# Will this change to a Trainium2 kernel pass its check?

The kernel runs 3 model parts in a row (starcoder3, gmlpb, pe) on the 8 cores of one Trainium2 chip. It is written with Tile and Bass and kept as a source tree under src/, which a build step joins into one file. The check builds it, runs it in the instruction-level simulator with the race detector on, and compares the outputs with a reference. The source before the change passes.

## The change

~~~diff
--- a/src/gmlpb/layer.py
+++ b/src/gmlpb/layer.py
@@ -68,5 +68,5 @@
         rows.collect(k, 0, "gm_x")
         block(k, 1, lambda: k.mem["gm_x"][:], meet, lambda: k.rest.send(meet, range(1, 3)))
         pe_layer.early_loads(k, "repeated", "gm_zr11")
-    return low
+    low.write()
 
--- a/src/pe/attend.py
+++ b/src/pe/attend.py
@@ -8,6 +8,7 @@
 from src.pe.config import COLS, DIM, HEADS, P, TILES, TOKENS
 from src.pe.owned import scale
 OUT = BANKS["mixed"]
+EXTRA = 4
 def query_tile(k, t, head):
     m, dims, bank = k.mem, slice(DIM * head, DIM * head + DIM), OUT
     return Tile(
@@ -20,7 +21,7 @@
         bank=bank,
         last=head == HEADS - 1,
     )
-def run(k):
+def run(k, extra):
     m = k.mem
     weights, turned = Ring([f"pe_p{i}" for i in range(3)]), Ring([f"pe_pT{i}" for i in range(3)])
     att, banks = Attention(k, Ring(BANKS["scores"]), weights, turned, Ring(BANKS["turned"])), Ring(BANKS["beside"])
@@ -33,7 +34,10 @@
         if i == 2:
             scaled.append(scale(k, 0))
         t, one = divmod(i - HEADS - 2, HEADS)
-        others = [lambda mixed: idle(k, (5, 4, 3)[min(i, 2)], banks)]
+        if i >= EXTRA and extra:
+            others = [lambda mixed, one=extra.pop(0): one(banks)]
+        else:
+            others = [lambda mixed: idle(k, (5, 4, 3)[min(i, 2)], banks)]
         return ([lambda mixed: project(t, one, mixed)] if 0 <= t < TILES else []) + others
     def mixed_out(t):
         return m["pe_mix"][:, P * t : P * t + P], k.bank(OUT)[:, 0:P]
--- a/src/pe/layer.py
+++ b/src/pe/layer.py
@@ -18,7 +18,7 @@
     k.stream.hold([behind])
     k.stream.send(what[name]())
 def late_loads(k):
-    k.stream.hold(["pe_h1"])
+    k.stream.hold(["sc_high_recv4"])
     k.stream.send([loads.weights(k, "down"), loads.weights(k, "up")])
 def send_parts(k, meet, pieces):
     for t, j in pieces:
@@ -26,7 +26,7 @@
 def gather(k, meet, name):
     for half in range(2):
         meet.gather_turned(k.mem[f"{name}{half}"][:], k.mem[f"{name}_own{half}"])
-def run(k, before):
+def run(k):
     m = k.mem
     y1 = Output(k, "y1", lambda t: m["gm_y"][16 * t : 16 * t + 16, :], 512, k.outs[1][:, :], range(4))
     quarters = [m[f"pe_out{q}"] for q in range(WIDTH // QUARTER)]
@@ -48,17 +48,15 @@
         k.rest.send(meet, range(3, 4))
         y1.send(meet)
         k.rest.fill("pe_h")
+        k.rest.send(meet, range(4, 5))
         late_loads(k)
         k.rest.sums(5)
-        for one in (*before, y1):
-            one.write()
+        high[0].send(meet)
+        y1.write()
         qkv.run(k)
         table(k, ACT.Exp)
-        k.rest.send(meet, range(4, 5))
-        high[0].send(meet)
-        attend.run(k)
+        attend.run(k, k.rest.pieces(5))
         send_parts(k, meet, [(t, j) for t in range(TILES) for j in range(COLS)])
-        k.rest.sums(5)
         late = [f"pe_recv{TILES - 1}{COLS - 1}"]
         k.sends.hold(late)
         for one in high[1:3]:
@@ -66,7 +64,7 @@
         k.stream.hold(late)
         for one in high[:2]:
             one.write()
-        warm(k, 10, "pe_parts")
+        warm(k, 8, "pe_parts")
         with section(k, "pe_mid"):
             sums, turns, spare = Ring([0, 1]), Ring([2, 3]), Ring([4])
             owned.collect_attention(k, sums)
@@ -80,7 +78,6 @@
         meet.phase_over()
         with section(k, "pe_scale"):
             owned.scale(k, 1)
-        k.sends.hold(["pe_h21"])
         for one in high[3:]:
             one.send(meet)
         owned.base(k, 1, lambda cols: m["pe_x4"][:, cols])
--- a/src/schedule.py
+++ b/src/schedule.py
@@ -25,6 +25,6 @@
     layer.queries(k)
     layer.attention(k)
     layer.mlp(k)
-    low = gm_layer.run(k)
-    pe_layer.run(k, [low])
+    gm_layer.run(k)
+    pe_layer.run(k)
 
--- a/src/starcoder3/down.py
+++ b/src/starcoder3/down.py
@@ -28,13 +28,17 @@
         k.pe.matmul(psum, picker(k, TILES - 1, ROWS), m[f"sc_low_recv{TILES - 1}"][:], start=True, stop=False)
         k.DVE.wait(k.PE.mark(k.pe.matmul(psum, w, m["sc_x1B"][:, 0:512], start=False, stop=True)))
         k.DVE.mark(k.dve.tensor_copy(m["sc_y0_last"][first:ROWS, :], psum[first:ROWS, :]))
-def high_rows(k, chunk, j, banks):
+def high_rows(k, chunk, j, banks, by_act=False):
     m, rows, cols, bank = k.mem, chunk.rows, slice(512 * j, 512 * j + 512), banks.take(k.PE)
     x1 = m[f"sc_x1{chunk.name}"]
     received = [m[f"sc_high_recv{t}"][:, 512 * (j - 1) : 512 * j] for t in chunk.tiles]
-    psum, summed = add_parts(k, bank, received, rows, [])
-    k.DVE.wait(summed)
-    point = k.DVE.mark(k.dve.tensor_tensor(x1[:, cols], psum, x1[:, cols], OP.add))
+    psum, summed = add_parts(k, bank, received, rows, [(m["ident"][0:rows, 0:rows], x1[:, cols])] if by_act else [])
+    if by_act:
+        k.ACT.wait(summed)
+        point = k.ACT.mark(k.act.copy(x1[:, cols], psum))
+    else:
+        k.DVE.wait(summed)
+        point = k.DVE.mark(k.dve.tensor_tensor(x1[:, cols], psum, x1[:, cols], OP.add))
     banks.free(point)
     return point
 assert COLS == 6
--- a/src/starcoder3/rest.py
+++ b/src/starcoder3/rest.py
@@ -36,6 +36,11 @@
                 down.high_rows(k, (A, B)[i // PIECES], 1 + i % PIECES, banks)
             banks.over(k)
         self.summed = steps.stop
+    def pieces(self, n):
+        steps = range(self.summed, self.summed + n)
+        self.summed = steps.stop
+        args = [((A, B)[i // PIECES], 1 + i % PIECES) for i in steps]
+        return [lambda banks, one=one: down.high_rows(self.k, *one, banks, by_act=True) for one in args]
     def output(self, tiles):
         k = self.k
         chunk = A if tiles.start < B.first else B
~~~

## Review

The diff makes attend.run pop deferred high-row pieces from a list while i is at least EXTRA. How many times, and in what order, is the closure list built around that hunk called, and which banks does it hand to each piece?

~~~text
$ cat -n src/pe/attend.py | sed -n '1,70p'
1	from src.common.arena import BANKS
2	from src.common.attention import Attention, Tile
3	from src.common.order import Ring
4	from src.common.parts import Parts
5	from src.common.setup import idle
6	from src.common.weave import run as run_woven
7	from src.common.weave import weave
8	from src.pe.config import COLS, DIM, HEADS, P, TILES, TOKENS
9	from src.pe.owned import scale
10	OUT = BANKS["mixed"]
11	def query_tile(k, t, head):
12	    m, dims, bank = k.mem, slice(DIM * head, DIM * head + DIM), OUT
13	    return Tile(
14	        query=lambda: m["pe_q"][dims, P * t : P * t + P],
15	        keys=lambda: m["pe_k"][dims, :],
16	        masks=[],
17	        value=lambda j: m["pe_v"][:, j, dims],
18	        n=TILES,
19	        out=lambda: k.bank(bank)[dims, 0:P],
20	        bank=bank,
21	        last=head == HEADS - 1,
22	    )
23	def run(k):
24	    m = k.mem
25	    weights, turned = Ring([f"pe_p{i}" for i in range(3)]), Ring([f"pe_pT{i}" for i in range(3)])
26	    att, banks = Attention(k, Ring(BANKS["scores"]), weights, turned, Ring(BANKS["turned"])), Ring(BANKS["beside"])
27	    parts, scaled = Parts(k, banks), []
28	    def project(t, j, mixed):
29	        cols = slice(512 * j, 512 * j + 512)
30	        pairs = [(m["pe_mix"][:, P * t : P * t + P], m["pe_wo"][:, 0, cols])]
31	        parts.group(f"pe_part{t}{j}", m[f"pe_part{t}{j}"][:], pairs, [[mixed[t], scaled]])
32	    def pieces(i):
33	        if i == 2:
34	            scaled.append(scale(k, 0))
35	        t, one = divmod(i - HEADS - 2, HEADS)
36	        others = [lambda mixed: idle(k, (5, 4, 3)[min(i, 2)], banks)]
37	        return ([lambda mixed: project(t, one, mixed)] if 0 <= t < TILES else []) + others
38	    def mixed_out(t):
39	        return m["pe_mix"][:, P * t : P * t + P], k.bank(OUT)[:, 0:P]
40	    def everything():
41	        steps = [query_tile(k, t, head) for t in range(TILES) for head in range(HEADS)]
42	        mixed = yield from weave(k, att, steps, HEADS, mixed_out, pieces)
43	        for i in range(len(steps) + 2, HEADS * (TILES + 1) + 2):
44	            for piece in pieces(i):
45	                piece(mixed)
46	        yield
47	    run_woven(k, "pe_att", att, banks, HEADS * TILES + 3, everything(), "pe_mix")
48	    assert COLS == HEADS and TOKENS == P * TILES
~~~

Lines 40-47 of attend.py hand pieces to weave and then call it for i from len(steps)+2 up to HEADS*(TILES+1)+2; Ring(BANKS["beside"]) supplies the banks. Following the weave import at lines 6-7: for which i does weave call pieces, and are the closures run at once, before the pop default could go wrong?

~~~text
$ cat -n src/common/weave.py | sed -n '1,60p'
1	from src.common.order import section
2	def weave(k, att, steps, heads, mixed_out, pieces, act_turns=lambda i: i % 3 == 2):
3	    mixed, n = {}, len(steps)
4	    for i in range(n + 2):
5	        work = list(pieces(i))
6	        for following in ([steps[0]] if i == 0 else []) + steps[i + 1 : i + 2]:
7	            att.begin(following)
8	        if i < n:
9	            att.middle(steps[i])
10	        for piece in work[: len(work) // 2]:
11	            piece(mixed)
12	        if 0 < i <= n:
13	            att.turn(steps[i - 1], act_turns(i))
14	        for piece in work[len(work) // 2 :]:
15	            piece(mixed)
16	        if i > 1:
17	            before = steps[i - 2]
18	            done = att.product(before)
19	            if before.last:
20	                u = (i - 2) // heads
21	                out, psum = mixed_out(u)
22	                k.ACT.wait(done)
23	                mixed[u] = att.out_credit[before.bank] = k.ACT.mark(k.act.copy(out, psum))
24	        yield i
25	    return mixed
26	def run(k, name, att, banks, iterations, it, mix, before=None, after=None):
27	    with section(k, name):
28	        if before:
29	            before()
30	        for _ in range(iterations):
31	            next(it)
32	        att.over(mix)
33	        banks.over(k)
34	        if after:
35	            after()
~~~

weave.py calls pieces for i from 0 to n+1 and runs each closure in the same turn, attend.py lines 43-45 take the later i, so pops happen in order. The popped pieces are high_rows of down.py per the diff. What orders the psum bank and the x1 write there?

~~~text
$ cat -n src/starcoder3/down.py | sed -n '1,70p'
1	from src.common.collect import add_parts, picker, shifted
2	from src.common.kern import OP
3	from src.common.order import section
4	from src.starcoder3.config import A, B, CHUNKS, COLS, P, ROWS, TILES, UP_BLOCKS
5	def group(k, parts, t, j):
6	    m, chunk = k.mem, A if t < B.first else B
7	    at = P * (t - chunk.first)
8	    pairs = [(m[f"sc_hid{chunk.name}{b}"][:, at : at + P], m[f"sc_wd{j}"][:, b, :]) for b in range(UP_BLOCKS)]
9	    if j == 0:
10	        parts.group(f"sc_low_part{t}", m[f"sc_low_part{t}"][:], pairs)
11	    else:
12	        parts.group(f"sc_high_part{t}", m[f"sc_high_part{t}"][:, 512 * (j - 1) : 512 * j], pairs)
13	def send(k, meet, which, tiles):
14	    pairs = [(k.mem[f"sc_{which}_recv{t}"][:], k.mem[f"sc_{which}_part{t}"][:]) for t in tiles]
15	    for some in [[pair] for pair in pairs] if which == "low" else [pairs]:
16	        meet.scatter_rows(*some)
17	def low_rows(k, bank):
18	    m, cols, rows = k.mem, slice(0, 512), 16 * (TILES - 1)
19	    received = [m[f"sc_low_recv{t}"][:] for t in range(TILES - 1)]
20	    residual = [(shifted(k, c.rows, 16 * c.first, rows), m[f"sc_x1{c.name}"][:, cols]) for c in CHUNKS]
21	    psum, summed = add_parts(k, bank, received, rows, residual)
22	    k.DVE.wait(summed)
23	    return k.DVE.mark(k.dve.tensor_copy(m["sc_y0"][:], psum))
24	def last_low_rows(k, bank):
25	    m, first = k.mem, 16 * (TILES - 1)
26	    with section(k, "sc_low_last"):
27	        psum, w = k.bank(bank)[0:ROWS, :], shifted(k, B.rows, 16 * B.first, ROWS)
28	        k.pe.matmul(psum, picker(k, TILES - 1, ROWS), m[f"sc_low_recv{TILES - 1}"][:], start=True, stop=False)
29	        k.DVE.wait(k.PE.mark(k.pe.matmul(psum, w, m["sc_x1B"][:, 0:512], start=False, stop=True)))
30	        k.DVE.mark(k.dve.tensor_copy(m["sc_y0_last"][first:ROWS, :], psum[first:ROWS, :]))
31	def high_rows(k, chunk, j, banks):
32	    m, rows, cols, bank = k.mem, chunk.rows, slice(512 * j, 512 * j + 512), banks.take(k.PE)
33	    x1 = m[f"sc_x1{chunk.name}"]
34	    received = [m[f"sc_high_recv{t}"][:, 512 * (j - 1) : 512 * j] for t in chunk.tiles]
35	    psum, summed = add_parts(k, bank, received, rows, [])
36	    k.DVE.wait(summed)
37	    point = k.DVE.mark(k.dve.tensor_tensor(x1[:, cols], psum, x1[:, cols], OP.add))
38	    banks.free(point)
39	    return point
40	assert COLS == 6
~~~

In the diff, rest.py gains pieces(n) and layer.py moves k.rest.send and drops k.rest.sums(5). How do sums, fill and send in rest.py count the steps?

~~~text
$ cat -n src/starcoder3/rest.py | sed -n '1,70p'
1	from src.common.arena import BANKS
2	from src.common.order import Ring, section
3	from src.common.parts import Parts
4	from src.common.root import Output
5	from src.starcoder3 import down
6	from src.starcoder3.config import A, B, COLS, TILES
7	PIECES = COLS - 1
8	ORDER = [(1, 1), *((0, j) for j in range(1, COLS)), *((1, j) for j in range(2, COLS))]
9	ORDER += [(t, j) for t in B.tiles for j in range(1, COLS)]
10	class Rest:
11	    def __init__(self, k, gaps):
12	        self.k, self.gaps, self.made, self.sent, self.summed, self.turn = k, gaps, 0, 0, 0, 0
13	    def fill(self, gap):
14	        k, groups = self.k, range(self.made, min(self.made + self.gaps[gap], PIECES * TILES))
15	        if not groups:
16	            return
17	        self.turn += 1
18	        with section(k, f"sc_rest{self.turn}"):
19	            parts = Parts(k, Ring(BANKS["rest"]), ("act",))
20	            for g in groups:
21	                down.group(k, parts, *ORDER[g])
22	            parts.banks.over(k)
23	        self.made = groups.stop
24	    def buffers(self, tiles):
25	        return [self.k.mem[f"sc_high_recv{t}"][:] for t in tiles]
26	    def send(self, meet, tiles):
27	        assert not any(t in tiles for t, _ in ORDER[self.made :])
28	        down.send(self.k, meet, "high", tiles)
29	        self.sent = tiles.stop
30	    def sums(self, n):
31	        k, steps = self.k, range(self.summed, self.summed + n)
32	        assert self.sent >= (A.n if steps.stop <= PIECES else TILES)
33	        with section(k, f"sc_sums{self.summed}"):
34	            banks = Ring(BANKS["rest"])
35	            for i in steps:
36	                down.high_rows(k, (A, B)[i // PIECES], 1 + i % PIECES, banks)
37	            banks.over(k)
38	        self.summed = steps.stop
39	    def output(self, tiles):
40	        k = self.k
41	        chunk = A if tiles.start < B.first else B
42	        def rows(t):
43	            first = 16 * (t - chunk.first)
44	            return k.mem[f"sc_x1{chunk.name}"][first : first + 16, 512:]
45	        out = k.outs[0][128 * tiles.start : 128 * tiles.stop, 512:]
46	        return Output(k, f"y0_high{tiles.start}", rows, 512 * PIECES, out, tiles)
~~~

down.py lines 31-39 show a DVE add into x1 after summed; rest.py lines 30-38 assert that sent covers the tiles, and new pieces has no such assertion. In pe/layer.py, from the hunks of the diff, what stands around the moved send(4,5), late_loads, high[0].send and attend.run?

~~~text
$ cat -n src/pe/layer.py | sed -n '1,80p'
1	from src.common.exchange import meeting
2	from src.common.kern import ACT
3	from src.common.order import Ring, section
4	from src.common.parts import Parts
5	from src.common.root import LastOutput, Output
6	from src.common.setup import idle, table, warm
7	from src.gmlpb import rows
8	from src.pe import attend, enter, loads, mlp, owned, qkv
9	from src.pe.config import COLS, QUARTER, TILES, WIDTH
10	def early_loads(k, name, behind):
11	    repeated = [("pe_scales", ("ls_a", "ls_m")), ("pe_bias", ("b_o", "b_down"))]
12	    what = {
13	        "tables": lambda: [loads.tables(k)],
14	        "qkv": lambda: [loads.w_qkv(k)],
15	        "o": lambda: [loads.weights(k, "o")],
16	        "repeated": lambda: [loads.repeated(k, *one) for one in repeated],
17	    }
18	    k.stream.hold([behind])
19	    k.stream.send(what[name]())
20	def late_loads(k):
21	    k.stream.hold(["pe_h1"])
22	    k.stream.send([loads.weights(k, "down"), loads.weights(k, "up")])
23	def send_parts(k, meet, pieces):
24	    for t, j in pieces:
25	        meet.scatter_rows((k.mem[f"pe_recv{t}{j}"][:], k.mem[f"pe_part{t}{j}"][:]))
26	def gather(k, meet, name):
27	    for half in range(2):
28	        meet.gather_turned(k.mem[f"{name}{half}"][:], k.mem[f"{name}_own{half}"])
29	def run(k, before):
30	    m = k.mem
31	    y1 = Output(k, "y1", lambda t: m["gm_y"][16 * t : 16 * t + 16, :], 512, k.outs[1][:, :], range(4))
32	    quarters = [m[f"pe_out{q}"] for q in range(WIDTH // QUARTER)]
33	    y2 = LastOutput(k, quarters, lambda t, cols: m[f"pe_y{cols.start // QUARTER}"][16 * t : 16 * t + 16, :], k.outs[2], range(TILES))
34	    recv = [m[f"pe_recv{t}{j}"][:] for t in range(TILES) for j in range(COLS)]
35	    high = [k.rest.output(range(t, t + 1)) for t in range(5)]
36	    roots = [one.all[:] for one in (y1, *high)] + [one[:] for one in quarters]
37	    outs = [m[f"pe_h{i}"][:] for i in range(2)] + recv + [m[f"pe_h2{i}"][:] for i in range(2)] + roots
38	    outs += k.rest.buffers(range(3, 5))
39	    n = len(outs) + len(quarters)
40	    rows.collect(k, 1, "gm_y")
41	    with meeting(k, outs, n=n, phases=2, roots=len(roots)) as meet:
42	        k.rest.fill("pe_norm")
43	        enter.stats(k)
44	        enter.norm(k)
45	        gather(k, meet, "pe_h")
46	        owned.base(k, 0, lambda cols: m["gm_y"][0:48, :])
47	        k.sends.hold(["pe_h1"])
48	        k.rest.send(meet, range(3, 4))
49	        y1.send(meet)
50	        k.rest.fill("pe_h")
51	        late_loads(k)
52	        k.rest.sums(5)
53	        for one in (*before, y1):
54	            one.write()
55	        qkv.run(k)
56	        table(k, ACT.Exp)
57	        k.rest.send(meet, range(4, 5))
58	        high[0].send(meet)
59	        attend.run(k)
60	        send_parts(k, meet, [(t, j) for t in range(TILES) for j in range(COLS)])
61	        k.rest.sums(5)
62	        late = [f"pe_recv{TILES - 1}{COLS - 1}"]
63	        k.sends.hold(late)
64	        for one in high[1:3]:
65	            one.send(meet)
66	        k.stream.hold(late)
67	        for one in high[:2]:
68	            one.write()
69	        warm(k, 10, "pe_parts")
70	        with section(k, "pe_mid"):
71	            sums, turns, spare = Ring([0, 1]), Ring([2, 3]), Ring([4])
72	            owned.collect_attention(k, sums)
73	            idle(k, 8, spare)
74	            owned.norm(k, turns)
75	            sums.over(k)
76	            turns.over(k)
77	            spare.over(k)
78	        table(k, ACT.Gelu_apprx_tanh)
79	        gather(k, meet, "pe_h2")
80	        meet.phase_over()
~~~

layer.py line 21 holds the stream behind pe_h1, line 47 holds sends, and line 57 sends tile 4 only after qkv and table; in the diff the stream hold names sc_high_recv4 and tile 4 goes before the late loads. Where is hold defined?

~~~text
$ grep -rnE 'def (hold|send|write|meeting|scatter_rows|gather_turned|phase_over|wait|mark|take|free|over|add_parts|arrived)\b|class |\.hold\(|def begin|def middle|"sc_x1|sc_high_' src
src/starcoder3/down.py:12:        parts.group(f"sc_high_part{t}", m[f"sc_high_part{t}"][:, 512 * (j - 1) : 512 * j], pairs)
src/starcoder3/down.py:13:def send(k, meet, which, tiles):
src/starcoder3/down.py:20:    residual = [(shifted(k, c.rows, 16 * c.first, rows), m[f"sc_x1{c.name}"][:, cols]) for c in CHUNKS]
src/starcoder3/down.py:29:        k.DVE.wait(k.PE.mark(k.pe.matmul(psum, w, m["sc_x1B"][:, 0:512], start=False, stop=True)))
src/starcoder3/down.py:33:    x1 = m[f"sc_x1{chunk.name}"]
src/starcoder3/down.py:34:    received = [m[f"sc_high_recv{t}"][:, 512 * (j - 1) : 512 * j] for t in chunk.tiles]
src/starcoder3/config.py:12:class Chunk:
src/starcoder3/layer.py:41:    k.stream.hold([f"sc_h1B{PIECES - 1}"])
src/starcoder3/layer.py:57:        k.stream.hold(["sc_recv1"])
src/starcoder3/layer.py:75:        k.stream.hold([f"sc_h2A{PIECES - 1}"])
src/starcoder3/layer.py:80:        k.stream.hold([f"sc_recv{TILES - 1}"])
src/starcoder3/layer.py:91:    k.stream.hold(["sc_h2B0"])
src/starcoder3/kv.py:31:def send(k, meet):
src/starcoder3/q.py:15:class Queries:
src/starcoder3/q.py:51:    def over(self):
src/starcoder3/plan.py:10:        at(f"sc_x1{c.name}", [c.rows, WIDTH], BF16, s + 6144 * i, ("start", "end"))
src/starcoder3/plan.py:33:        at(f"sc_high_part{t}", [128, 512 * (COLS - 1)], BF16, RB + SLOT * t + 1024, ("sc_upB" if t == 1 else "gm_0", "gm_1" if t < 3 else "pe_in"))
src/starcoder3/plan.py:34:        at(f"sc_high_recv{t}", [128, 512 * (COLS - 1)], BF16, RD + 5120 * t, ("gm_0" if t < 2 else "gm_1" if t == 2 else "pe_in", "end"))
src/starcoder3/rest.py:10:class Rest:
src/starcoder3/rest.py:25:        return [self.k.mem[f"sc_high_recv{t}"][:] for t in tiles]
src/starcoder3/rest.py:26:    def send(self, meet, tiles):
src/starcoder3/rest.py:44:            return k.mem[f"sc_x1{chunk.name}"][first : first + 16, 512:]
src/starcoder3/loads.py:39:        x1 = k.mem[f"sc_x1{c.name}"]
src/starcoder3/loads.py:40:        out.append((f"sc_x1{c.name}", [(x1[16 * n : 16 * n + 16, :], own_tile(k, x, t)) for n, t in enumerate(c.tiles)]))
src/starcoder3/attend.py:28:class Woven:
src/starcoder3/attend.py:60:def send(k, meet, t, pieces=range(COLS)):
src/starcoder3/ln1.py:44:def send(k, meet, chunk):
src/starcoder3/residual.py:8:    x1, row = k.mem[f"sc_x1{chunk.name}"], k.ins["starcoder3_" + name][:].unsqueeze(0)
src/starcoder3/residual.py:12:    x1, stats = m[f"sc_x1{chunk.name}"], m["small"][0:rows, 16 + 6 * j : 22 + 6 * j]
src/starcoder3/residual.py:23:    x1, n, mv = k.mem[f"sc_x1{chunk.name}"], k.mem[f"sc_n2{chunk.name}{g}"], k.mem["small"][:, 52:54]
src/pe/layer.py:18:    k.stream.hold([behind])
src/pe/layer.py:21:    k.stream.hold(["pe_h1"])
src/pe/layer.py:47:        k.sends.hold(["pe_h1"])
src/pe/layer.py:63:        k.sends.hold(late)
src/pe/layer.py:66:        k.stream.hold(late)
src/pe/layer.py:83:        k.sends.hold(["pe_h21"])
src/pe/layer.py:88:        k.stream.hold(["pe_h21"])
src/common/parts.py:1:class Parts:
src/common/kern.py:9:class Engine:
src/common/kern.py:20:class Kern:
(77 lines in all)
~~~

sc_high_part3 and 4 have their end at pe_in and sc_high_recv3 and 4 begin there (starcoder3/plan.py lines 33-34); the definition of hold was cut off at 40 of 77 lines. Which lines of common define the meeting?

~~~text
$ grep -rnE '^(class|def) |    def |sems?\b|semaphore|BANKS =|hold' src/common/exchange.py
5:class Meeting:
6:    def __init__(self, k, cc, n, phases, roots):
8:        self.locals, self.root_locals = list(cc.sems[n : n + phases]), list(cc.sems[n + phases : n + phases + roots])
10:    def to_root(self, out, pieces):
11:        sem, local = self.cc.sems[self.turn], self.root_locals.pop(0) if self.root_locals else None
20:                moves.append(([bass.Src(rows)], [bass.Dst(piece(rank), rid=root.rid, pnc=root.pnc, write_sem=sem.sem)]))
21:            self.cc.remote_dma_fused([bass.RemoteDMATransfer(dma_engine_mask=masks[rank], pieces=moves)], local_sem=local)
25:                self.cc.wait_inc(sem, sum(bin(mask).count("1") for mask in masks), acquire=[out])
26:    def exchange(self, out, mine, source=None, **pattern):
28:    def exchanges(self, triples, **pattern):
29:        sem, total = self.cc.sems[self.turn], 0
32:            total += self.cc.remote_dma_broadcast_einops(out, mine, remote_sem=sem, local_sem=self.local, **pattern)
34:        self.cc.wait_inc(sem, total, acquire=[out for out, _, _ in triples])
35:    def phase_over(self):
40:    def gather(self, out, mine, pattern):
42:    def scatter(self, out, mine, pattern, source=None):
44:    def gather_turned(self, all_, own):
46:    def scatter_rows(self, *pairs):
49:def meeting(k, outs, stream=None, n=None, phases=0, roots=0):
51:    with k.tc.collective(replica_groups=EVERYONE, shared_outs=outs, sems=n + phases + roots, stream=stream) as cc:
54:        assert one.turn == n and not one.root_locals, "a semaphore of the meeting is not used"
~~~

exchange.py shows one semaphore per turn (lines 10-34), so order alone sets the numbering, but local semaphores of a phase and of the root are separate lists. What does phase_over at lines 35-39 await?

~~~text
$ cat -n src/common/exchange.py | sed -n '1,56p'
1	from contextlib import contextmanager
2	from concourse import bass, mybir
3	from concourse.libnrt import PhysicalAddress, get_dma_mask_from_physical, logical_to_physical_core_id
4	from src.common.kern import CORES, EVERYONE
5	class Meeting:
6	    def __init__(self, k, cc, n, phases, roots):
7	        self.k, self.cc, self.turn, self.sources = k, cc, 0, []
8	        self.locals, self.root_locals = list(cc.sems[n : n + phases]), list(cc.sems[n + phases : n + phases + roots])
9	        self.local = self.locals.pop(0) if phases else None
10	    def to_root(self, out, pieces):
11	        sem, local = self.cc.sems[self.turn], self.root_locals.pop(0) if self.root_locals else None
12	        self.turn += 1
13	        for arm in self.k.tc.SwitchCoreId([mybir.EngineType.Pool]):
14	            rank = arm.logical % CORES
15	            places = [logical_to_physical_core_id(arm.logical - rank + r, arm.node_id_4) for r in range(CORES)]
16	            root = PhysicalAddress.from_phys(places[0], node_id=arm.node_id_4)
17	            masks = [get_dma_mask_from_physical(place, places[0]) for place in places]
18	            moves = []
19	            for piece, rows in pieces:
20	                moves.append(([bass.Src(rows)], [bass.Dst(piece(rank), rid=root.rid, pnc=root.pnc, write_sem=sem.sem)]))
21	            self.cc.remote_dma_fused([bass.RemoteDMATransfer(dma_engine_mask=masks[rank], pieces=moves)], local_sem=local)
22	            if local:
23	                self.cc.wait_inc(local, bin(masks[rank]).count("1"), acquire_for_writing=[rows for _, rows in pieces])
24	            if rank == 0:
25	                self.cc.wait_inc(sem, sum(bin(mask).count("1") for mask in masks), acquire=[out])
26	    def exchange(self, out, mine, source=None, **pattern):
27	        self.exchanges([(out, mine, source)], **pattern)
28	    def exchanges(self, triples, **pattern):
29	        sem, total = self.cc.sems[self.turn], 0
30	        self.turn += 1
31	        for out, mine, source in triples:
32	            total += self.cc.remote_dma_broadcast_einops(out, mine, remote_sem=sem, local_sem=self.local, **pattern)
33	            self.sources.append(mine if source is None else source)
34	        self.cc.wait_inc(sem, total, acquire=[out for out, _, _ in triples])
35	    def phase_over(self):
36	        if self.local and self.sources:
37	            n = len(self.sources) * self.k.nc.gpsimd.remote_dma_broadcast_local_sem_inc
38	            self.cc.wait_inc(self.local, n, acquire_for_writing=self.sources)
39	        self.local, self.sources = self.locals.pop(0) if self.locals else None, []
40	    def gather(self, out, mine, pattern):
41	        self.exchange(out, mine, repeat=pattern)
42	    def scatter(self, out, mine, pattern, source=None):
43	        self.exchange(out, mine, source, rearrange=pattern)
44	    def gather_turned(self, all_, own):
45	        self.gather(all_.rearrange("q c b t -> q c (b t)"), own[:].rearrange("q b t -> q (b t)"), "R q f -> S q R f")
46	    def scatter_rows(self, *pairs):
47	        self.exchanges([(received, parts, None) for received, parts in pairs], rearrange="R (S p) f -> S (R p) f")
48	@contextmanager
49	def meeting(k, outs, stream=None, n=None, phases=0, roots=0):
50	    n = n or len(outs)
51	    with k.tc.collective(replica_groups=EVERYONE, shared_outs=outs, sems=n + phases + roots, stream=stream) as cc:
52	        one = Meeting(k, cc, n, phases, roots)
53	        yield one
54	        assert one.turn == n and not one.root_locals, "a semaphore of the meeting is not used"
55	        one.phase_over()
~~~

exchange.py lines 29-34 give each turn its own semaphore; in lines 35-39 phase_over passes the count of that phase to wait_inc, so the counts per phase matter. Which HEADS and TILES do the names imported at attend.py line 8 have, bounding the i that pop pieces?

~~~text
$ grep -rnE '^[A-Z][A-Z_, ]* = |\bat\(|^def |^    for ' src/pe/config.py
1:P = 128
2:TOKENS, WIDTH, HIDDEN, CORES = 384, 1024, 4096, 8
3:KT, TILES = WIDTH // P, TOKENS // P
4:HALF = KT // 2
5:ROWS = 16 * TILES
6:HEADS, DIM = 2, 64
7:SCALE = 0.125
8:UP_BLOCKS = HIDDEN // CORES // P
9:COLS = WIDTH // 512
10:QUARTER = WIDTH // 4
~~~

config.py gives HEADS 2 and TILES 3, so attend.py line 43 runs i = 8 and 9 after weave's 0 to 7, and five pops at i = 4 to 8 all occur. Where do late weights, pe tiles and root buffers lie, and which fill precedes the tile-4 send?

~~~text
$ grep -rnE 'rest\.fill|Rest\(|gaps|^(RA|RB|RC|RD|SLOT|[A-Z]+) = .*[0-9]{4}|at\(f?"(pe_w|pe_up|pe_down|pe_part|pe_recv|pe_h|pe_q|pe_k|pe_out|pe_x|y|out|low|\{)|_all|ident"|"beside"|"rest"' src
src/starcoder3/config.py:4:SCALE = 0.088388348
src/starcoder3/layer.py:66:        parts = Parts(k, Ring(BANKS["rest"]), ("act",))
src/starcoder3/layer.py:115:        k.rest.fill("upB")
src/starcoder3/layer.py:125:        k.rest.fill("low0")
src/starcoder3/layer.py:129:        k.rest.fill("low1")
src/starcoder3/kv.py:9:        which = m["ident"][0:4, 0:4].unsqueeze(2).to_broadcast([4, 4, ROWS])
src/starcoder3/kv.py:22:        view, turned = flip(k, TURNED, [m["sc_v_own"][:, g, :] for g in range(2)], m["ident"][:], P)
src/starcoder3/plan.py:3:SLOT = 6144
src/starcoder3/rest.py:11:    def __init__(self, k, gaps):
src/starcoder3/rest.py:12:        self.k, self.gaps, self.made, self.sent, self.summed, self.turn = k, gaps, 0, 0, 0, 0
src/starcoder3/rest.py:14:        k, groups = self.k, range(self.made, min(self.made + self.gaps[gap], PIECES * TILES))
src/starcoder3/rest.py:19:            parts = Parts(k, Ring(BANKS["rest"]), ("act",))
src/starcoder3/rest.py:34:            banks = Ring(BANKS["rest"])
src/starcoder3/attend.py:33:        self.banks = Ring(BANKS["beside"])
src/starcoder3/ln1.py:26:    return flip(k, BANKS["first_norm"][g], [block(n, j) for j in range(PIECE)], m["ident"][:], 16 * TILES)
src/starcoder3/ln1.py:37:        view, turned = flip(k, 5, [raw[:, j, :] for j in range(PIECE)], k.mem["ident"][:], 4 * PIECES)
src/starcoder3/ln1.py:55:                    turned = k.pe.transpose(view[64 * half : 64 * half + 64, j, :], block, m["ident"][:])
src/pe/layer.py:42:        k.rest.fill("pe_norm")
src/pe/layer.py:50:        k.rest.fill("pe_h")
src/pe/plan.py:6:    at("pe_wqkv", [128, KT, 384], BF16, RC, ("gm_1", "pe_in"))
src/pe/plan.py:7:    at("pe_wo", [128, 1, WIDTH], BF16, RC + 2 * SLOT, ("gm_1", "pe_att"))
src/pe/plan.py:8:    at("pe_wup", [128, KT, 512], BF16, RE + 8192, ("pe_in", "pe_mlp"))
src/pe/plan.py:9:    at("pe_wdown", [128, UP_BLOCKS, WIDTH], BF16, RF, ("pe_in", "pe_mlp"))
src/pe/plan.py:18:        at(f"pe_h_own{i}", [128, HALF, ROWS], BF16, places["h2own"] + 1024 + 384 * i, ("pe_in", "pe_in"))
src/pe/plan.py:19:        at(f"pe_h2_own{i}", [128, HALF, ROWS], BF16, places["h2own"] + 1792 + 384 * i, ("pe_mid", "pe_mid"))
src/pe/plan.py:20:        at(f"pe_h{i}", [128, 8, HALF, ROWS], BF16, RA + 3072 * i, ("pe_in", "pe_in"))
src/pe/plan.py:21:        at(f"pe_h2{i}", [128, 8, HALF, ROWS], BF16, RA + 6144 + 3072 * i, ("pe_in", "pe_mlp"))
src/pe/plan.py:22:    at("pe_q", [128, TOKENS], BF16, s, ("pe_in", "pe_att"))
src/pe/plan.py:23:    at("pe_k", [128, TOKENS], BF16, s + 768, ("pe_in", "pe_att"))
src/pe/plan.py:35:            at(f"pe_part{t}{j}", [128, 512], BF16, RA + 12800 + 2048 * t + 1024 * j, ("pe_att", "pe_mlp"))
src/pe/plan.py:36:            at(f"pe_recv{t}{j}", [128, 512], BF16, RA + 18944 + 2048 * t + 1024 * j, ("pe_in", "pe_mlp"))
src/pe/plan.py:37:    at("pe_x4", [ROWS, WIDTH], F32, RA + 25088, ("pe_in", "pe_mlp"))
src/pe/plan.py:39:    at("pe_hid", [128, UP_BLOCKS, TOKENS], BF16, places["mix"] + 768, ("pe_mlp", "pe_mlp"))
src/pe/plan.py:42:        at(f"pe_out{q}", [128, TILES, QUARTER], BF16, RB + SLOT + 1536 * q, ("pe_in", "end"))
src/pe/enter.py:30:            view, turned = flip(k, 6 + i, [wide[:, t, :] for t in range(TILES)], m["ident"][:], P)
src/pe/attend.py:26:    att, banks = Attention(k, Ring(BANKS["scores"]), weights, turned, Ring(BANKS["turned"])), Ring(BANKS["beside"])
src/pe/qkv.py:41:        view, turned = flip(k, 5, [value[:, P * i : P * i + P] for i in range(TILES)], m["ident"][:], P)
src/schedule.py:22:    k.rest = Rest(k, GAPS)
src/common/flip.py:24:    view, turned = flip(k, bank, [block(b) for b in blocks], k.mem["ident"][:], rows)
src/common/arena.py:4:SLAB = 207 * 1024
(59 lines in all)
~~~

pe/plan.py lines 8-9 place the late weights from pe_in; recv4 lives to the end (starcoder3/plan.py line 34), and pe/layer.py lines 42 and 50 fill before tile 4 goes, but of the roots the lines show only the place of pe_out (pe/plan.py line 42). From Ring and section in order.py: who waits at bank take?

~~~text
$ cat -n src/common/order.py | sed -n '1,70p'
1	from contextlib import contextmanager
2	class Line:
3	    def __init__(self, k, engine, name):
4	        self.k, self.engine, self.count = k, engine, 0
5	        self.sem = k.tc.alloc_semaphore(name)
6	    def mark(self, instruction):
7	        instruction.then_inc(self.sem, 1)
8	        self.count += 1
9	        return self, self.count, self.k.section_id
10	    def wait(self, *points):
11	        for point in points:
12	            if isinstance(point, list):
13	                self.wait(*point)
14	            elif point and point[2] == self.k.section_id:
15	                self.engine.wait_ge(point[0].sem, point[1])
16	    def wait_own(self):
17	        self.engine.wait_ge(self.sem, self.count)
18	class Ring:
19	    def __init__(self, buffers):
20	        self.buffers, self.credit, self.turn, self.at = list(buffers), [None] * len(buffers), 0, 0
21	    def take(self, writer):
22	        self.at = self.turn % len(self.buffers)
23	        self.turn += 1
24	        writer.wait(self.credit[self.at])
25	        return self.buffers[self.at]
26	    def free(self, points, at=None):
27	        self.credit[self.at if at is None else at] = points
28	    def over(self, k):
29	        for name, points in zip(self.buffers, self.credit):
30	            if points:
31	                k.over(points, name)
32	@contextmanager
33	def section(k, name):
34	    k.section_id += 1
35	    for line in k.lines:
36	        line.count = 0
37	    k.touched, k.listed, k.users, done = {}, {}, {}, {}
38	    with k.tc.tile_critical(name=name, done=done):
39	        yield
40	        unnamed = set(k.users) - {tensor[:].tensor.name for tensor in k.touched.values()}
41	        assert not unnamed, f"{unnamed} not named in the section: Tile would wait for everything"
42	        for name, tensor in k.touched.items():
43	            points = k.listed.get(name) or k.ends(tensor)
44	            for point in points:
45	                done.setdefault((point[0].sem, point[1]), []).append(tensor[:])
46	        for line in k.lines:
47	            if line.count:
48	                done.setdefault((line.sem, line.count), [])
49	    k.touched = k.listed = None
~~~

order.py lines 21-31 order bank reuse by the last credit, and lines 42-45 release each touched tensor at k.listed or k.ends; section entry waiting was not shown, being inside tile_critical. In common/kern.py, what does ends take for sc_x1B, now read by PE and written by ACT, and does hold appear?

~~~text
$ cat -n src/common/kern.py | sed -n '1,80p'
1	from concourse import mybir
2	from src.common.arena import Arena
3	from src.common.order import Line
4	BF16, F32 = mybir.dt.bfloat16, mybir.dt.float32
5	OP, ACT = mybir.AluOpType, mybir.ActivationFunctionType
6	AX = mybir.AxisListType
7	CORES = 8
8	EVERYONE = [list(range(CORES))]
9	class Engine:
10	    def __init__(self, k, engine, line):
11	        self.k, self.engine, self.line = k, engine, line
12	    def __getattr__(self, name):
13	        method = getattr(self.engine, name)
14	        def call(*args, **kwargs):
15	            for operand in (*args, *kwargs.values()):
16	                if hasattr(operand, "tensor"):
17	                    self.k.users.setdefault(operand.tensor.name, set()).add(self.line)
18	            return method(*args, **kwargs)
19	        return call
20	class Kern:
21	    def __init__(self, tc, ins, outs):
22	        self.tc, self.nc, self.ins, self.outs = tc, tc.nc, ins, outs
23	        nc = tc.nc
24	        self.pid = nc.sync.partition_id()
25	        self.section_id, self.touched, self.listed, self.users = 0, None, None, {}
26	        self.mem = Arena(nc, self.touch)
27	        self.banks = [nc.alloc_psum_tensor(f"bank{i}", [128, 512], F32) for i in range(8)]
28	        engines = (("pe", nc.tensor), ("act", nc.scalar), ("dve", nc.vector), ("pool", nc.gpsimd))
29	        self.lines = [Line(self, engine, name + "_line") for name, engine in engines]
30	        self.PE, self.ACT, self.DVE, self.POOL = self.lines
31	        self.pe, self.act, self.dve, self.pool = (Engine(self, line.engine, line) for line in self.lines)
32	        self.sp = nc.sync
33	    def touch(self, name, tensor):
34	        if self.touched is not None:
35	            self.touched[name] = tensor
36	    def ends(self, tensor):
37	        lines = self.users.get(tensor[:].tensor.name, ())
38	        if not lines or any(not line.count for line in lines):
39	            lines = self.lines
40	        return [(line, line.count) for line in lines if line.count]
41	    def over(self, points, *names):
42	        points = points if isinstance(points, list) else [points]
43	        if all(point[2] == self.section_id for point in points):
44	            for name in names:
45	                self.listed[name] = points
46	    def affine(self, name, tiles):
47	        i = ("g_a", "b_a", "g_m", "b_m").index(name)
48	        return self.mem["sc_affine"][:, i, tiles.start : tiles.stop]
49	    def bank(self, i):
50	        self.touch(i, self.banks[i])
51	        return self.banks[i][:]
52	    def bank16(self, i):
53	        return self.bank(i).bitcast(BF16)
~~~

common/kern.py lines 36-40 give the final counts of the engines that used a tensor (of all engines with marks if one of its users has none), so sc_x1B is covered for PE and ACT; hold does not appear there, so its body stays unread. What does the check report for the changed kernel, given that hold and the place of the other roots remain open?

## Verdict

1. The change moves five chunk-B sums from k.rest.sums(5) into attend.run, on ACT instead of DVE, sends tile 4 and high[0] earlier, moves low.write and drops one hold.
2. Lost pieces: config.py lines 3 and 6 give HEADS 2 and TILES 3. weave.py line 4 covers i = 0 to 7, attend.py line 43 adds 8 and 9, and the pops at 4 to 8 take five pieces.
3. Banks: each piece takes from the ring of "beside" and frees with its ACT point (order.py lines 21-27), so the next PE writer waits for the copy.
4. sc_x1B: the PE read precedes the ACT write through summed. order.py lines 42-45 and kern.py lines 36-40 release it at PE and ACT counts, before high[2] is sent.
5. sc_high_recv4 lives to the end (starcoder3/plan.py line 34). Its send now precedes the stream hold, and both fills in pe/layer.py (lines 42, 50) precede the send.
6. Semaphores: exchange.py lines 11-12 and 29-30 give each turn its own, in the same order on each core; the number of turns is unchanged.
7. The largest risk is a queue cycle through the new hold or the earlier high[0].send. In emission order each wait follows its producer, so likely none exists. The bodies of hold, Output and add_parts, and the place of the roots other than pe_out, were not read and stay open.

Forecast: passes.

## The check

~~~text
tile_stack_starcoder3_gmlpb_pe.py: 50 modules, 2050 lines
Relative error of output 0 in the simulator: 5.286e-03
Relative error of output 1 in the simulator: 7.751e-03
Relative error of output 2 in the simulator: 8.249e-03
1 passed
~~~

## What the pass rests on

The check passed with relative errors of 5.286e-03, 7.751e-03 and 8.249e-03; what hold does was not shown. From the diff, high_rows puts k.ACT.wait(summed) before the ACT copy: which matmul does summed mark in add_parts, in collect.py?

~~~text
$ grep -rnE 'matmul|mark\(|wait\(|return|def ' src/common/collect.py
1:def picker(k, t, rows):
2:    return k.mem["pick"][:, 128 - 16 * t : 128 - 16 * t + rows]
3:def shifted(k, count, shift, rows):
4:    return k.mem["wide"][0:count, 128 - shift : 128 - shift + rows]
5:def add_parts(k, bank, received, rows, extra, between=lambda i: None):
10:        last = k.pe.matmul(psum, w, m, start=i == 0, stop=i == len(pairs) - 1)
11:    return psum, k.PE.mark(last)
~~~

The new order puts k.rest.send of tile 4 before the late loads, which hold the stream behind sc_high_recv4. Where in src is hold defined?

~~~text
$ grep -rnE 'def hold|def idle|def send|\.take\(|\.free\(' src/common
src/common/flip.py:22:    rows, bank = own.shape[-1], banks.take(k.PE)
src/common/flip.py:28:    banks.free(read)
src/common/parts.py:11:        bank = self.banks.take(k.PE)
src/common/parts.py:22:        self.banks.free(done)
src/common/stream.py:6:    def hold(self, names):
src/common/stream.py:13:    def send(self, loads, **how):
src/common/setup.py:48:def idle(k, n, banks):
src/common/setup.py:49:    bank = banks.take(k.PE)
src/common/setup.py:53:    banks.free(k.PE.mark(last))
src/common/root.py:6:    def send(self, meet):
src/common/root.py:15:    def send(self, meet, i):
src/common/rope.py:7:        raw = k.mem[self.raws.take(k.ACT)][:, 0 : psum.shape[-1]]
src/common/rope.py:12:        bank = k.bank(self.banks.take(k.PE))[:, 0:n]
src/common/rope.py:22:        self.banks.free(free)
src/common/rope.py:25:            self.raws.free([turned, free], at)
src/common/attention.py:15:        scores = k.bank(self.scores.take(k.PE))[:, 0:width]
src/common/attention.py:27:        self.scores.free(tile.exp)
src/common/attention.py:36:        bank = self.banks.take(k.PE)
src/common/attention.py:42:        tile.turned = self.turned.take(line)
src/common/attention.py:46:        self.banks.free(tile.ready)
~~~

collect.py lines 10-11 mark the last of the accumulating matmuls as summed, and the hold is defined at stream.py line 6. Its body is still unread: on what does hold wait, and with what instruction?

~~~text
$ cat -n src/common/stream.py | sed -n '1,40p'
1	class Stream:
2	    def __init__(self, k, name, engine, depth):
3	        self.k, self.name, self.engine, self.turn = k, name, engine, 0
4	        self.held = k.tc.alloc_semaphore(f"{name}_held")
5	        self.ring = [k.tc.alloc_semaphore(f"{name}{i}") for i in range(depth)]
6	    def hold(self, names):
7	        done = {}
8	        with self.k.tc.tile_critical(name=f"{self.name}_hold{self.turn}", done=done):
9	            tensors = [self.k.mem[x][:] for x in names]
10	            self.engine.keepalive_nop([self.engine.lower_ap(x) for x in tensors])
11	            self.engine.nop().then_inc(self.held, 1)
12	            done[(self.held, 1)] = tensors
13	    def send(self, loads, **how):
14	        assert len(loads) <= len(self.ring)
15	        done = {}
16	        with self.k.tc.tile_critical(name=f"{self.name}_{self.turn}", done=done):
17	            for name, dmas, *sources in loads:
18	                sem = self.ring[self.turn % len(self.ring)]
19	                self.turn += 1
20	                for out, in_ in dmas:
21	                    self.engine.dma_start(out=out, in_=in_, **how).then_inc(sem, 16)
22	                done[(sem, 16 * len(dmas))] = [self.k.mem[x][:] for x in (name, *sources)]
~~~

stream.py lines 6-12 show that hold names the tensors in a keepalive nop and increments a semaphore. collect.py lines 10-11 show that summed marks the last matmul of the group. The wait on it is the one new cross-engine wait in the diff's ACT branch: does the check need it?

In the ACT branch of high_rows, k.ACT.wait(summed) guards the copy against the PE group of add_parts: the copy reads the PSUM bank that these matmuls fill, and overwrites the columns of sc_x1B that the ident matmul reads. Inside the pe_att section Tile likely adds no order between engines, and earlier ACT waits cover earlier PE marks. Without the wait, the copy should run beside the matmuls, so the race detector should report the bank or sc_x1B.

~~~diff
--- a/src/starcoder3/down.py
+++ b/src/starcoder3/down.py
@@ -34,7 +34,6 @@
     received = [m[f"sc_high_recv{t}"][:, 512 * (j - 1) : 512 * j] for t in chunk.tiles]
     psum, summed = add_parts(k, bank, received, rows, [(m["ident"][0:rows, 0:rows], x1[:, cols])] if by_act else [])
     if by_act:
-        k.ACT.wait(summed)
         point = k.ACT.mark(k.act.copy(x1[:, cols], psum))
     else:
         k.DVE.wait(summed)
~~~

Data race: the build should pass, then the simulator should stop with a RaceCondition between a PE matmul and the ACT copy in down.py, on a PSUM bank of the "beside" ring or on sc_x1B.

~~~text
tile_stack_starcoder3_gmlpb_pe.py: 50 modules, 2049 lines
E   concourse.bass_interp.WorkerRaceCondition: Worker process crashed during simulation: 1 (exit code 1), 2 (exit code 1), 3 (exit code 1), 4 (exit code 1), 5 (exit code 1), 6 (exit code 1), 7 (exit code 1), 8 (exit code 1)
E   Worker 1 raised bass_rust.PsumBankConflict: PSUM bank conflict (core 0): Activation READ(bank7) and the earlier PE WRITE(bank7) both use PSUM bank 7, partitions 0-31, and nothing orders them: the earlier instruction is PE instruction #1443 and engine Activation is only synchronized with PE instructions through #1439. Two engines may not access one 2048-byte PSUM bank within the same 32-partition quadrant at the same time, reads included and whether or not their bytes overlap (here partitions 0-47 on PE and 0-47 on Activation): the bank is one single-ported RAM per partition and the hardware does not arbitrate. On trn2 the NEFF runs to completion and NRT reports TRAINIUM_NC_ERROR_TYPE_PSUM_COLLISION (NRT_EXEC_COMPLETED_WITH_ERR, code 1004), a colliding read can return corrupted data and a colliding Activation or DVE write is mostly dropped; measured for every pairing of a PE write, an Activation read or write and a DVE read or write in one block, clean across quadrants and across banks. Order the two with a semaphore wait, or put them on different banks. (neuron-cc's scheduler fen
E   Prior Instruction I-7063 :  PE Matmult wait:S[pe_line]>=276 out=[dt.float32@bank7_set:[[512, 48], [1, 512]]] in=[dt.bfloat16@timed_kernel/sc_high_recv2_242_set:[[2560, 128], [1, 512]], dt.bfloat16@timed_kernel/pick_103_set+128:[[256, 128], [1, 48]]] start_tensor_calc=True stop_tensor_calc=False tile_size=(128, 64) tile_position=(0, 0)  layer=timed_kernel
E   Current Instruction I-7067 : ACT TensorCopy out=[dt.bfloat16@timed_kernel/sc_x1B_166_set+512:[[3072, 48], [1, 512]]] in=[dt.float32@bank7_set:[[512, 48], [1, 512]]]  update:S[act_line]++1 layer=timed_kernel
E   Prior WRITE AP: PhysicalAccessPattern(ap=[[512, 48], [1, 512]], offset=0, dtype=dt.float32, dynamic_ap_info=None, memref='bank7', memsetref='bank7_set', shape_register=None, bass_ap=None)
E   Current READ AP: PhysicalAccessPattern(ap=[[512, 48], [1, 512]], offset=0, dtype=dt.float32, dynamic_ap_info=None, memref='bank7', memsetref='bank7_set', shape_register=None, bass_ap=None)
E   Prior Instruction Traceback:
E     File "test_sim_stack_starcoder3_gmlpb_pe.py", line 1161, in test_tile_stack_starcoder3_gmlpb_pe
E       _rtest()
E     File "test_sim_stack_starcoder3_gmlpb_pe.py", line 867, in test_tile_stack_starcoder3_gmlpb_pe
E       _ret = tile_stack_starcoder3_gmlpb_pe_kernel(tc, ins, outs)
E     File "src/main.py:7, in tile_stack_starcoder3_gmlpb_pe_kernel
E       schedule__run(common_kern__Kern(tc, ins, outs))
E     File "src/schedule.py:18, in schedule__run
E       schedule__program(k)
E     File "src/schedule.py:29, in schedule__program
E       pe_layer__run(k)
E     File "src/pe/layer.py:58, in pe_layer__run
E       pe_attend__run(k, k.rest.pieces(5))
E     File "src/pe/attend.py:51, in pe_attend__run
E       common_weave__run(k, "pe_att", att, banks, pe_config__HEADS * pe_config__TILES + 3, everything(), "pe_mix")
E     File "src/common/weave.py:31, in common_weave__run
E       next(it)
E     File "src/pe/attend.py:46, in everything
E       mixed = yield from common_weave__weave(k, att, steps, pe_config__HEADS, mixed_out, pieces)
E     File "src/common/weave.py:15, in common_weave__weave
E       piece(mixed)
E     File "src/pe/attend.py:38, in <lambda>
E       others = [lambda mixed, one=extra.pop(0): one(banks)]
E     File "src/starcoder3/rest.py:43, in <lambda>
E       return [lambda banks, one=one: starcoder3_down__high_rows(self.k, *one, banks, by_act=True) for one in args]
E     File "src/starcoder3/down.py:35, in starcoder3_down__high_rows
E       psum, summed = common_collect__add_parts(k, bank, received, rows, [(m["ident"][0:rows, 0:rows], x1[:, cols])] if by_act else [])
E     File "src/common/collect.py:10, in common_collect__add_parts
E       last = k.pe.matmul(psum, w, m, start=i == 0, stop=i == len(pairs) - 1)
E     File "src/common/kern.py:18, in call
E       return method(*args, **kwargs)
E   Current Instruction Traceback:
E     File "test_sim_stack_starcoder3_gmlpb_pe.py", line 1161, in test_tile_stack_starcoder3_gmlpb_pe
E       _rtest()
...
E       point = k.ACT.mark(k.act.copy(x1[:, cols], psum))
E     File "src/common/kern.py:18, in call
E       return method(*args, **kwargs)
E   (The other workers' errors are in this exception's `raised`, and on stderr.)
1 failed
~~~

## Why

In the changed src/starcoder3/down.py, the by_act branch of high_rows lets ACT copy a PSUM bank into sc_x1B after k.ACT.wait(summed), where summed marks the last matmul of add_parts (src/common/collect.py, lines 10-11). With that wait the check passed. With only that wait removed, worker 1 raised PsumBankConflict on bank7: nothing ordered the ACT copy's read after the PE write of instruction #1443, since ACT was synchronized with PE only through #1439. The runs do not isolate the earlier sends, the hold on sc_high_recv4 or the dropped hold on pe_h21.

In the source before the change and in the version that passed, the engine emptying the bank in high_rows waited on summed first; with ACT's wait removed, the run failed.

Read before the verdict: src/pe/attend.py:1-70, src/common/weave.py:1-60, src/starcoder3/down.py:1-70, src/starcoder3/rest.py:1-70, src/pe/layer.py:1-80, src/common/exchange.py:1-56, src/common/order.py:1-70, src/common/kern.py:1-80.
